# Will this change to a Trainium2 kernel pass its check?

The kernel runs 3 model parts in a row (lintf, moonenc, read2) on the 8 cores of one Trainium2 chip. It is written with Tile and Bass and kept as a source tree under src/, which a build step joins into one file. The check builds it, runs it in the instruction-level simulator with the race detector on, and compares the outputs with a reference. The source before the change passes.

## The change

~~~diff
--- a/src/moonenc/config.py
+++ b/src/moonenc/config.py
@@ -8,5 +8,6 @@
 ROW = 64
 PE_A, AC_A, DV_A, PO_A = 5, 5, 12, 3
 PE_B, AC_B, DV_B = 4, 1, 5
-PE_C, AC_C, DV_C, PO_C = 9, 6, 9, 1
+PE_C, AC_C, DV_C, PO_C = 9, 8, 8, 5
+SECOND = (7, 0)
 
--- a/src/moonenc/mlp.py
+++ b/src/moonenc/mlp.py
@@ -1,4 +1,4 @@
-from src.common import banks, mm, warm
+from src.common import banks, mm, norm, warm
 from src.common.names import AF, OP, P
 from src.common.stream import RING
 from src.moonenc import config as C
@@ -7,33 +7,49 @@
 def wait_load(K, name):
     n = N["m." + name]
     K.pe.wait_ge(K.ring[n % RING], 16 * (n // RING + 1))
+def in_two(K, n, *ready):
+    pool, M, T = K.pool, K.m, K.mm
+    hi, lo = M.xs[n]
+    for semaphore, count in ready:
+        pool.wait_ge(semaphore, count)
+    pool.tensor_copy(hi[:], M.x[:]).then_inc(T.poC, 1)
+    pool.wait_ge(T.poC, 2 + 2 * n)
+    pool.tensor_tensor(lo[:], M.x[:], hi[:], OP.subtract).then_inc(T.poC, 1)
+def opened(K, n):
+    K.pe.wait_ge(K.mm.poC, 3 + 2 * n)
+    return [(K.c.ident[: C.OWN, : C.OWN], x[:]) for x in K.m.xs[n]]
 def merge(K, l, meanwhile):
-    pe, dve, M, T = K.pe, K.dve, K.m, K.mm
-    pe0, dv0 = l * C.PE_C, l * C.DV_C
+    pe, act, dve, M, T = K.pe, K.act, K.dve, K.m, K.mm
+    pe0, ac0, dv0 = l * C.PE_C, l * C.AC_C, l * C.DV_C
+    acc = banks.bank(K.pairs, 1)[: C.OWN, : C.D]
+    if l == 0:
+        pe.wait_ge(K.lm.y, 1)
+    mm.chain(pe, acc, [(K.c.ident[: C.OWN, : C.OWN], M.x0)] if l == 0 else opened(K, 1), stop=False)
     pe.wait_ge(T.land_mix[l], 16)
     x = M.mixA[:].rearrange("p s e -> p (s e)").rearrange("p (c b) -> p b c", b=4)
     for n in range(2):
         out = banks.half(K.pairs, 6 * n)
         mm.turn(pe, K.c.ident, [(out[: C.KP, b * C.OWN : (b + 1) * C.OWN], x[:, 2 * n + b, :]) for b in range(2)]).then_inc(T.peC, 1)
-    for n, engine in enumerate((dve, K.act)):
+    for n, engine in enumerate((dve, act)):
         src, dst = banks.half(K.pairs, 6 * n)[: C.KP, : 2 * C.OWN], M.mT[:, 2 * n : 2 * n + 2, :].rearrange("p b t -> p (b t)")
         engine.wait_ge(T.peC, pe0 + n + 1)
         if n == 0:
             dve.tensor_copy(dst, src).then_inc(T.dvC, 1)
         else:
-            K.act.activation(dst, src, AF.Copy).then_inc(T.acC, 1)
+            act.activation(dst, src, AF.Copy).then_inc(T.acC, 1)
     wait_load(K, f"wo{l}")
-    warm.spin(pe, K.c.ident, banks.bank(K.pairs, 1), 1)
     pe.wait_ge(T.dvC, dv0 + 1)
-    pe.wait_ge(T.acC, l * C.AC_C + 1)
-    acc = banks.bank(K.pairs, 1)[: C.OWN, : C.D]
-    mm.chain(pe, acc, [(M.mT[:, b, :], M.w["o"][:, b, :]) for b in range(C.KB)]).then_inc(T.peC, 1)
+    pe.wait_ge(T.acC, ac0 + 1)
+    mm.chain(pe, acc, [(M.mT[:, b, :], M.w["o"][:, b, :]) for b in range(C.KB)], start=False).then_inc(T.peC, 1)
     dve.wait_ge(T.peC, pe0 + 3)
-    dve.tensor_tensor(M.x[:], acc, M.x0 if l == 0 else M.x[:], OP.add).then_inc(T.dvC, 1)
-    dve.wait_ge(T.dvC, dv0 + 2)
+    norm.moments(dve, M.st, acc, C.D).then_inc(T.dvC, 1)
+    act.wait_ge(T.dvC, dv0 + 2)
+    act.activation(M.x[:], acc, AF.Copy).then_inc(T.acC, 1)
     meanwhile()
-    normed.rows(K, M.x[:], T.dvC, T.poC, l * C.PO_C, dv0 + 2)
-    normed.turned(K, M.hM, C.GAIN + 2 * l + 1, 1, T.peC, T.acC, T.dvC, pe0 + 3, l * C.AC_C + 1, dv0 + 2)
+    normed.rows(K, M.x[:], T.dvC, T.poC, l * C.PO_C, dv0 + 1, (T.acC, ac0 + 2))
+    if l == 0:
+        in_two(K, 0, (T.acC, ac0 + 2))
+    normed.turned(K, M.hM, C.GAIN + 2 * l + 1, 1, T.peC, T.acC, T.dvC, pe0 + 3, ac0 + 2, dv0 + 1)
 def hidden(K, l):
     pe, act, M, T = K.pe, K.act, K.m, K.mm
     for name in (f"up{l}0", f"up{l}1", f"b_up{l}"):
@@ -45,7 +61,7 @@
         for n in range(count):
             for b in normed.ORDER:
                 if m + n == 0:
-                    normed.wait_block(K, b, T.acC, T.dvC, l * C.AC_C + 1, l * C.DV_C + 2)
+                    normed.wait_block(K, b, T.acC, T.dvC, l * C.AC_C + 2, l * C.DV_C + 1)
                 k = C.KP + (b == C.KB - 1)
                 w = M.up[:k, b, :].rearrange("p (c m) -> p m c", m=C.HB)[:, m + n, :]
                 out = acc[:, n * C.OWN : (n + 1) * C.OWN]
@@ -58,18 +74,25 @@
     act.preload_act_table(AF.Exp)
 def second(K, l):
     pe, dve, M, T = K.pe, K.dve, K.m, K.mm
-    acc = banks.bank(K.pairs, 0)[: C.OWN, : C.D]
+    acc = banks.bank(K.pairs, C.SECOND[l])[: C.OWN, : C.D]
     row = slice(C.ROW, C.ROW + 1)
     wait_load(K, "b_dn")
     mm.chain(pe, acc, [(K.c.ones[row, : C.OWN], K.c.rows[row, l * C.D : (l + 1) * C.D])], stop=False)
+    if l == 0:
+        mm.chain(pe, acc, opened(K, 0), start=False, stop=False)
     for n in range(2):
         wait_load(K, f"dn{l}{n}")
     m = 0
     for g, count in enumerate(C.UP):
-        pe.wait_ge(T.acC, l * C.AC_C + 4 + g)
+        pe.wait_ge(T.acC, l * C.AC_C + 5 + g)
         last = mm.chain(pe, acc, [(M.hid[:, m + n, :], M.dn[:, m + n, :]) for n in range(count)], start=False, stop=g == 2)
         m += count
     last.then_inc(T.peC, 1)
     dve.wait_ge(T.peC, l * C.PE_C + 9)
-    dve.tensor_tensor(M.x[:] if l == 0 else M.y[:], acc, M.x[:], OP.add).then_inc(T.dvC, 1)
+    if l:
+        dve.tensor_tensor(M.y[:], acc, M.x[:], OP.add).then_inc(T.dvC, 1)
+def kept(K):
+    K.act.wait_ge(K.mm.dvA, C.DV_A + 3)
+    K.act.activation(K.m.x[:], banks.bank(K.pairs, C.SECOND[0])[: C.OWN, : C.D], AF.Copy).then_inc(K.mm.acC, 1)
+    in_two(K, 1, (K.mm.acC, C.AC_C), (K.lm.out_b, 16 * 2))
 
--- a/src/moonenc/normed.py
+++ b/src/moonenc/normed.py
@@ -1,18 +1,16 @@
 from src.common import banks, mm, norm
 from src.common.names import AF, OP
 from src.moonenc import config as C
-def rows(K, x, dv, po, po0, dv0, meanwhile=None):
+def rows(K, x, dv, po, po0, dv0, ready):
     dve, pool, M = K.dve, K.pool, K.m
     var = M.mv[:, 1:2]
-    norm.moments(dve, M.st, x, C.D).then_inc(dv, 1)
     dve.wait_ge(dv, dv0 + 1)
     dve.bn_aggr(M.mv[:], M.st[:]).then_inc(dv, 1)
     dve.wait_ge(dv, dv0 + 2)
     dve.tensor_scalar(var, var, C.EPS, None, OP.add).then_inc(dv, 1)
     pool.wait_ge(dv, dv0 + 3)
     norm.inverse(pool, M.rstd[:], var, K.c.half[: C.OWN]).then_inc(po, 1)
-    if meanwhile:
-        meanwhile()
+    dve.wait_ge(*ready)
     dve.wait_ge(po, po0 + 1)
     norm.center(dve, M.xh[:], x, M.mv[:, 0:1], M.rstd[:]).then_inc(dv, 1)
 def centered(K, x, dv, po, dv0):
--- a/src/moonenc/plan.py
+++ b/src/moonenc/plan.py
@@ -10,6 +10,7 @@
         z = Zone(nc, "wo", "m")
         self.qkvA = z.put("qkvA", [P, 6, 156], BF, at=12288)
         self.mixA = z.put("mixA", [OWN, 8, 52], BF)
+        late = z.put("hi1", [OWN, D], BF, at=8448), z.put("lo1", [OWN, D], BF)
         z = Zone(nc, "keep", "m", span=21696)
         self.x0 = y[:, :D]
         self.x = z.put("x", [OWN, D], F32)
@@ -21,6 +22,9 @@
         self.kT = z.put("kT", [P, 768], BF)
         self.tmp = z.put("tmp", [OWN, 4, 2, 8, 16], F32)
         z.at -= 4096
+        at = z.at
+        self.xs = [(z.put("hi0", [OWN, D], BF), z.put("lo0", [OWN, D], BF)), late]
+        z.at = at
         self.pr = z.put("pr", [P, 2, 768], BF)
         self.pT = z.put("pT", [P, 2, 6, P], BF)
         self.mix = z.put("mix", [P, 6, 52], BF)
--- a/src/moonenc/program.py
+++ b/src/moonenc/program.py
@@ -21,9 +21,15 @@
         e.wait_ge(T.vec, 6)
     fill.wait_all(K, K.pe, WINDOWS[0].stop)
     for l in range(2):
-        K.dve.wait_ge(K.lm.y if l == 0 else T.dvC, 1 if l == 0 else C.DV_C)
-        normed.centered(K, M.x0 if l == 0 else M.x[:], T.dvA, T.poA, l * C.DV_A)
+        x = M.x0
+        if l == 0:
+            K.dve.wait_ge(K.lm.y, 1)
+        else:
+            x = banks.bank(K.pairs, C.SECOND[0])[: C.OWN, : C.D]
+        normed.centered(K, x, T.dvA, T.poA, l * C.DV_A)
         project.scaled(K, l)
+        if l:
+            mlp.kept(K)
         if l == 0:
             late.window(K, LC.LATE_WINDOWS[0])
             spin(4, 2)
@@ -43,6 +49,7 @@
             fill.free(K)
             fill.window(K, WINDOWS[3])
             fill.wait_all(K, K.pe, WINDOWS[3].stop)
+            K.pe.wait_ge(T.acC, C.AC_C)
         attend.run(K, l)
         if l == 0:
             late.window(K, LC.LATE_WINDOWS[2])
--- a/src/read2/config.py
+++ b/src/read2/config.py
@@ -6,7 +6,7 @@
 _WINDOWS = (
     ((5, "act"), (6, "dve"), (5, "act")),
     ((2, "act"), (3, "dve"), (2, "act")),
-    ((5, "act"), (7, "act")),
+    ((5, "act"), (6, "act")),
     ((5, "act"), (7, "act"), (6, "act"), (5, "dve"), (7, "dve"), (6, "dve")),
     ((5, "act"), (7, "act"), (6, "act"), (5, "act")),
     ((5, "act"), (7, "act"), (6, "act"), (4, "dve"), (5, "dve"), (7, "dve")),
--- a/src/read2/program.py
+++ b/src/read2/program.py
@@ -4,7 +4,7 @@
 def enter(K):
     def spin(count):
         warm.spin(K.pe, K.c.ident, banks.bank(K.pairs, 3), count)
-    K.dve.wait_ge(K.mm.dvC, 18)
+    K.dve.wait_ge(K.mm.dvC, 15)
     mlp.enter(K)
     fill.window(K, WINDOWS[5])
     spin(3)
~~~

## Review

The change moves the residual of the middle encoder into PSUM and into bf16 hi and lo tiles. What is the order of the whole middle encoder in src/moonenc/program.py, and which waits stand around merge and second?

~~~text
$ cat -n src/moonenc/program.py | sed -n '1,59p'
1	from src.common import banks, warm
2	from src.lintf import config as LC
3	from src.lintf import late
4	from src.moonenc import attend, mlp, normed, project
5	from src.moonenc import config as C
6	from src.read2 import fill
7	from src.read2.config import WINDOWS
8	def prepare(K):
9	    K.pool.memset(K.m.hM[96:, 3, :], 1.0).then_inc(K.mm.vec, 1)
10	    for n, t in enumerate((K.m.qT, K.m.kT)):
11	        K.pool.wait_ge(K.mm.vec, 3 + n)
12	        K.pool.memset(t[:], 0.0).then_inc(K.mm.vec, 1)
13	def run(K):
14	    M, T = K.m, K.mm
15	    def spin(bank, count):
16	        warm.spin(K.pe, K.c.ident, banks.bank(K.pairs, bank), count)
17	    for n, sends in (("ready", 1), ("mix", 1), ("h", 4), ("p", 4)):
18	        K.pool.wait_ge(getattr(K.lm, "out_" + n), 16 * sends)
19	    K.pool.sem_inc(T.vec, 1)
20	    for e in (K.pe, K.act, K.dve):
21	        e.wait_ge(T.vec, 6)
22	    fill.wait_all(K, K.pe, WINDOWS[0].stop)
23	    for l in range(2):
24	        K.dve.wait_ge(K.lm.y if l == 0 else T.dvC, 1 if l == 0 else C.DV_C)
25	        normed.centered(K, M.x0 if l == 0 else M.x[:], T.dvA, T.poA, l * C.DV_A)
26	        project.scaled(K, l)
27	        if l == 0:
28	            late.window(K, LC.LATE_WINDOWS[0])
29	            spin(4, 2)
30	        else:
31	            fill.window(K, WINDOWS[2])
32	            spin(4, 1)
33	        normed.turned(K, M.hT, C.GAIN + 2 * l, 0, T.peA, T.acA, T.dvA, l * C.PE_A, l * C.AC_A, l * C.DV_A, rows=3)
34	        spin(4, 2)
35	        project.sums(K, l)
36	        project.turn_by_position(K, l)
37	        if l == 0:
38	            late.window(K, LC.LATE_WINDOWS[1])
39	            spin(0, 6)
40	            late.send(K, 0)
41	            late.wait_all(K, K.pe, LC.LATE_WINDOWS[1].stop)
42	        else:
43	            fill.free(K)
44	            fill.window(K, WINDOWS[3])
45	            fill.wait_all(K, K.pe, WINDOWS[3].stop)
46	        attend.run(K, l)
47	        if l == 0:
48	            late.window(K, LC.LATE_WINDOWS[2])
49	            fill.window(K, WINDOWS[1])
50	            mlp.merge(K, l, lambda: (late.window(K, LC.LATE_WINDOWS[3]), spin(0, 5), fill.wait_all(K, K.pe, WINDOWS[1].stop)))
51	            late.send(K, 1)
52	            late.wait_all(K, K.pe, 12)
53	        else:
54	            late.total(K, 1)
55	            spin(0, 3)
56	            mlp.merge(K, l, lambda: (fill.window(K, WINDOWS[4]), spin(0, 2), K.pe.wait_ge(K.lm.y, 3)))
57	            fill.wait_all(K, K.pe, WINDOWS[4].stop)
58	        mlp.hidden(K, l)
59	        mlp.second(K, l)
~~~

The change to src/moonenc/mlp.py is printed only as a diff, so its unchanged lines are partly hidden. What do hidden and second in that file wait for and increment, line by line?

~~~text
$ cat -n src/moonenc/mlp.py | sed -n '1,74p'
1	from src.common import banks, mm, warm
2	from src.common.names import AF, OP, P
3	from src.common.stream import RING
4	from src.moonenc import config as C
5	from src.moonenc import normed
6	from src.order import N
7	def wait_load(K, name):
8	    n = N["m." + name]
9	    K.pe.wait_ge(K.ring[n % RING], 16 * (n // RING + 1))
10	def merge(K, l, meanwhile):
11	    pe, dve, M, T = K.pe, K.dve, K.m, K.mm
12	    pe0, dv0 = l * C.PE_C, l * C.DV_C
13	    pe.wait_ge(T.land_mix[l], 16)
14	    x = M.mixA[:].rearrange("p s e -> p (s e)").rearrange("p (c b) -> p b c", b=4)
15	    for n in range(2):
16	        out = banks.half(K.pairs, 6 * n)
17	        mm.turn(pe, K.c.ident, [(out[: C.KP, b * C.OWN : (b + 1) * C.OWN], x[:, 2 * n + b, :]) for b in range(2)]).then_inc(T.peC, 1)
18	    for n, engine in enumerate((dve, K.act)):
19	        src, dst = banks.half(K.pairs, 6 * n)[: C.KP, : 2 * C.OWN], M.mT[:, 2 * n : 2 * n + 2, :].rearrange("p b t -> p (b t)")
20	        engine.wait_ge(T.peC, pe0 + n + 1)
21	        if n == 0:
22	            dve.tensor_copy(dst, src).then_inc(T.dvC, 1)
23	        else:
24	            K.act.activation(dst, src, AF.Copy).then_inc(T.acC, 1)
25	    wait_load(K, f"wo{l}")
26	    warm.spin(pe, K.c.ident, banks.bank(K.pairs, 1), 1)
27	    pe.wait_ge(T.dvC, dv0 + 1)
28	    pe.wait_ge(T.acC, l * C.AC_C + 1)
29	    acc = banks.bank(K.pairs, 1)[: C.OWN, : C.D]
30	    mm.chain(pe, acc, [(M.mT[:, b, :], M.w["o"][:, b, :]) for b in range(C.KB)]).then_inc(T.peC, 1)
31	    dve.wait_ge(T.peC, pe0 + 3)
32	    dve.tensor_tensor(M.x[:], acc, M.x0 if l == 0 else M.x[:], OP.add).then_inc(T.dvC, 1)
33	    dve.wait_ge(T.dvC, dv0 + 2)
34	    meanwhile()
35	    normed.rows(K, M.x[:], T.dvC, T.poC, l * C.PO_C, dv0 + 2)
36	    normed.turned(K, M.hM, C.GAIN + 2 * l + 1, 1, T.peC, T.acC, T.dvC, pe0 + 3, l * C.AC_C + 1, dv0 + 2)
37	def hidden(K, l):
38	    pe, act, M, T = K.pe, K.act, K.m, K.mm
39	    for name in (f"up{l}0", f"up{l}1", f"b_up{l}"):
40	        wait_load(K, name)
41	    warm.spin(pe, K.c.ident, banks.bank(K.pairs, 6), 2)
42	    m = 0
43	    for g, count in enumerate(C.UP):
44	        acc = banks.bank(K.pairs, 4 + g)
45	        for n in range(count):
46	            for b in normed.ORDER:
47	                if m + n == 0:
48	                    normed.wait_block(K, b, T.acC, T.dvC, l * C.AC_C + 1, l * C.DV_C + 2)
49	                k = C.KP + (b == C.KB - 1)
50	                w = M.up[:k, b, :].rearrange("p (c m) -> p m c", m=C.HB)[:, m + n, :]
51	                out = acc[:, n * C.OWN : (n + 1) * C.OWN]
52	                last = pe.matmul(out, w, M.hM[:k, b, :], start=b == 0, stop=b == 3, skip_group_check=True)
53	        last.then_inc(T.peC, 1)
54	        act.wait_ge(T.peC, l * C.PE_C + 6 + g)
55	        dst = M.hid[:, m : m + count, :].rearrange("p m t -> p (m t)")
56	        act.activation(dst, acc[:, : count * C.OWN], AF.Gelu_apprx_tanh).then_inc(T.acC, 1)
57	        m += count
58	    act.preload_act_table(AF.Exp)
59	def second(K, l):
60	    pe, dve, M, T = K.pe, K.dve, K.m, K.mm
61	    acc = banks.bank(K.pairs, 0)[: C.OWN, : C.D]
62	    row = slice(C.ROW, C.ROW + 1)
63	    wait_load(K, "b_dn")
64	    mm.chain(pe, acc, [(K.c.ones[row, : C.OWN], K.c.rows[row, l * C.D : (l + 1) * C.D])], stop=False)
65	    for n in range(2):
66	        wait_load(K, f"dn{l}{n}")
67	    m = 0
68	    for g, count in enumerate(C.UP):
69	        pe.wait_ge(T.acC, l * C.AC_C + 4 + g)
70	        last = mm.chain(pe, acc, [(M.hid[:, m + n, :], M.dn[:, m + n, :]) for n in range(count)], start=False, stop=g == 2)
71	        m += count
72	    last.then_inc(T.peC, 1)
73	    dve.wait_ge(T.peC, l * C.PE_C + 9)
74	    dve.tensor_tensor(M.x[:] if l == 0 else M.y[:], acc, M.x[:], OP.add).then_inc(T.dvC, 1)
~~~

The change moves the moments call of rows out and adds a ready argument. What do centered, turned and wait_block in src/moonenc/normed.py wait for and increment?

~~~text
$ cat -n src/moonenc/normed.py | sed -n '1,49p'
1	from src.common import banks, mm, norm
2	from src.common.names import AF, OP
3	from src.moonenc import config as C
4	def rows(K, x, dv, po, po0, dv0, meanwhile=None):
5	    dve, pool, M = K.dve, K.pool, K.m
6	    var = M.mv[:, 1:2]
7	    norm.moments(dve, M.st, x, C.D).then_inc(dv, 1)
8	    dve.wait_ge(dv, dv0 + 1)
9	    dve.bn_aggr(M.mv[:], M.st[:]).then_inc(dv, 1)
10	    dve.wait_ge(dv, dv0 + 2)
11	    dve.tensor_scalar(var, var, C.EPS, None, OP.add).then_inc(dv, 1)
12	    pool.wait_ge(dv, dv0 + 3)
13	    norm.inverse(pool, M.rstd[:], var, K.c.half[: C.OWN]).then_inc(po, 1)
14	    if meanwhile:
15	        meanwhile()
16	    dve.wait_ge(po, po0 + 1)
17	    norm.center(dve, M.xh[:], x, M.mv[:, 0:1], M.rstd[:]).then_inc(dv, 1)
18	def centered(K, x, dv, po, dv0):
19	    dve, pool, M = K.dve, K.pool, K.m
20	    mean, var = M.mv[:, 0:1], M.mv[:, 1:2]
21	    norm.moments(dve, M.st, x, C.D).then_inc(dv, 1)
22	    dve.wait_ge(dv, dv0 + 1)
23	    dve.bn_aggr(M.mv[:], M.st[:]).then_inc(dv, 1)
24	    dve.wait_ge(dv, dv0 + 2)
25	    dve.tensor_scalar(M.xh[:], x, mean, None, OP.subtract).then_inc(dv, 1)
26	    dve.tensor_scalar(var, var, C.EPS, None, OP.add).then_inc(dv, 1)
27	    pool.wait_ge(dv, dv0 + 4)
28	    norm.inverse(pool, M.rstd[:], var, K.c.half[: C.OWN]).then_inc(po, 1)
29	def turned(K, out, gain, pair, pe, ac, dv, pe0, ac0, dv0, rows=4):
30	    x = K.m.xh[:].rearrange("p (c b) -> p b c", b=4)
31	    K.pe.wait_ge(dv, dv0 + rows)
32	    for n in range(2):
33	        bank = banks.half(K.pairs, 2 * pair + n)
34	        pairs = [(bank[: C.KP, b * C.OWN : (b + 1) * C.OWN], x[:, 2 * n + b, :]) for b in range(2)]
35	        mm.turn(K.pe, K.c.ident, pairs).then_inc(pe, 1)
36	    for n, engine, mark in ((0, K.dve, dv), (1, K.act, ac)):
37	        bank = banks.half(K.pairs, 2 * pair + n)
38	        engine.wait_ge(pe, pe0 + n + 1)
39	        for b in range(2):
40	            src, dst = bank[: C.KP, b * C.OWN : (b + 1) * C.OWN], out[: C.KP, 2 * n + b, :]
41	            at = gain + 4 * (2 * n + b)
42	            g = K.c.cols[: C.KP, at : at + 1]
43	            if n == 0:
44	                K.dve.tensor_scalar(dst, src, g, None, OP.mult).then_inc(mark, 1)
45	            else:
46	                K.act.activation(dst, src, AF.Copy, scale=g).then_inc(mark, 1)
47	ORDER = (0, 2, 1, 3)
48	def wait_block(K, b, ac, dv, ac0, dv0):
49	    K.pe.wait_ge(dv if b < 2 else ac, dv0 + 5 + b if b < 2 else ac0 + b - 1)
~~~

src/moonenc/program.py imports src/moonenc/project.py, which follows centered. Which banks and engines does it use for layer one, and does it touch bank 7 before kept reads it?

~~~text
$ cat -n src/moonenc/project.py | sed -n '1,56p'
1	from src.common import banks, exchange
2	from src.common.names import AF, OP
3	from src.common.stream import RING
4	from src.moonenc import config as C
5	from src.moonenc import normed
6	from src.order import N
7	def tables(K):
8	    pool, c, M = K.pool, K.c, K.mm
9	    for n in ("cos", "sin"):
10	        pool.wait_ge(K.ring[N["m." + n] % RING], 16 * (N["m." + n] // RING + 1))
11	    pool.tensor_scalar(c.turn[:, 0], c.turn_raw[:], C.SCALE, None, OP.mult).then_inc(M.vec, 1)
12	    pool.tensor_copy(c.turn[:, 1], c.turn_raw[:]).then_inc(M.vec, 1)
13	def scaled(K, l):
14	    pool, M, po, base = K.pool, K.m, K.mm.poA, l * C.PO_A
15	    pool.wait_ge(po, base + 1)
16	    pool.wait_ge(K.mm.vec, 2)
17	    pool.tensor_scalar(M.turn[:], K.c.turn[:], M.rstd[:], None, OP.mult).then_inc(po, 1)
18	    pool.tensor_scalar(M.rq[:], M.rstd[:], C.SCALE, None, OP.mult).then_inc(po, 1)
19	def sums(K, l):
20	    pe, M, T = K.pe, K.m, K.mm
21	    for n, name in enumerate("qkv"):
22	        load = N[f"m.w{name}{l}"]
23	        pe.wait_ge(K.ring[load % RING], 16 * (load // RING + 1))
24	        out = banks.bank(K.pairs, 2 + n)[: C.OWN, : C.D]
25	        for b in normed.ORDER:
26	            if n == 0:
27	                normed.wait_block(K, b, T.acA, T.dvA, l * C.AC_A, l * C.DV_A)
28	            last = pe.matmul(out, M.hT[:, b, :], M.w[name][:, b, :], start=b == 0, stop=b == 3)
29	        last.then_inc(T.peA, 1)
30	def turn_by_position(K, l):
31	    act, dve, pool, M, T = K.act, K.dve, K.pool, K.m, K.mm
32	    pe0, ac0, dv0 = l * C.PE_A, l * C.AC_A, l * C.DV_A
33	    qk = K.pairs[1][: C.OWN, :, : C.D].rearrange("p t (h e) -> p t h e", e=C.E)
34	    for e in (act, dve):
35	        e.wait_ge(T.poA, (l + 1) * C.PO_A)
36	    for n, factor in enumerate((M.rq, M.rstd)):
37	        act.wait_ge(T.peA, pe0 + 3 + n)
38	        act.activation(M.qkv[:, :, n, 32:], qk[:, n, :, 32:], AF.Copy, scale=factor[:]).then_inc(T.acA, 1)
39	    v = banks.bank(K.pairs, 4)[: C.OWN, : C.D].rearrange("p (h e) -> p h e", e=C.E)
40	    act.wait_ge(T.peA, pe0 + 5)
41	    act.activation(M.qkv[:, :, 2, :], v, AF.Copy, scale=M.rstd[:]).then_inc(T.acA, 1)
42	    out = getattr(T, f"out_qkv{l}")
43	    pool.wait_ge(T.acA, ac0 + 5)
44	    exchange.scatter(pool, M.qkvA[:, :, 104:], M.qkv[:, :, 2, :], T.land_v[l], out, "R (i r) S c -> S (R r) i c", r=16)
45	    src = qk[:, :, :, :32].rearrange("p t h (m two) -> p two t h m", two=2)
46	    dst = M.qkv[:, :, 0:2, :32].rearrange("p h t (m two) -> p two t h m", two=2)
47	    cos, sin = (M.turn[:, :, n, :].unsqueeze(2).to_broadcast([C.OWN, 2, 8, 16]) for n in range(2))
48	    dve.wait_ge(T.acA, ac0 + 4)
49	    for n, (part, table) in enumerate(((0, cos), (1, sin), (1, cos), (0, sin))):
50	        dve.tensor_tensor(M.tmp[:, n], src[:, part], table, OP.mult).then_inc(T.dvA, 1)
51	    for n, op in enumerate((OP.subtract, OP.add)):
52	        dve.wait_ge(T.dvA, dv0 + 8 + 2 * n)
53	        dve.tensor_tensor(dst[:, n], M.tmp[:, 2 * n], M.tmp[:, 2 * n + 1], op).then_inc(T.dvA, 1)
54	    pool.wait_ge(T.dvA, dv0 + 12)
55	    src = M.qkv[:, :, 0:2, :].rearrange("p h t e -> p h (t e)")
56	    exchange.scatter(pool, M.qkvA[:, :, :104], src, T.land_qkv[l], out, "R (i r) S c -> S (R r) i c", r=16)
~~~

The change alters one entry of the windows in src/read2/config.py from bank 7 to bank 6. What does the rest of that file say of banks and of the order of the windows?

~~~text
$ cat -n src/read2/config.py | sed -n '1,20p'
1	D, WIDE, EXTRA, HID, OWN, EPS = 576, 416, 160, 192, 16, 1e-6
2	KB, KP = 6, 96
3	GROUPS, TILES = 6, 8
4	HALF = 288
5	SLOT = (1, 2, 3, 0, 4, 5)
6	_WINDOWS = (
7	    ((5, "act"), (6, "dve"), (5, "act")),
8	    ((2, "act"), (3, "dve"), (2, "act")),
9	    ((5, "act"), (7, "act")),
10	    ((5, "act"), (7, "act"), (6, "act"), (5, "dve"), (7, "dve"), (6, "dve")),
11	    ((5, "act"), (7, "act"), (6, "act"), (5, "act")),
12	    ((5, "act"), (7, "act"), (6, "act"), (4, "dve"), (5, "dve"), (7, "dve")),
13	    ((6, "act"), (7, "dve"), (6, "act")),
14	    ((6, "act"), (7, "act"), (4, "dve")),
15	)
16	_BLOCKS = [(g, b) for g in range(6) for b in range(4)]
17	UNITS = _BLOCKS[:12] + [(0, 4), (1, 4), (2, 4)] + _BLOCKS[12:16] + [(3, 4)] + _BLOCKS[16:20] + [(4, 4)] + _BLOCKS[20:] + [(5, 4)]
18	FILL = sum(_WINDOWS, ())
19	_ENDS = [sum(map(len, _WINDOWS[: n + 1])) for n in range(len(_WINDOWS))]
20	WINDOWS = [range(end - len(w), end) for w, end in zip(_WINDOWS, _ENDS)]
~~~

src/moonenc/program.py imports src/read2/fill.py, which issues the windows. How does it use the bank numbers and which waits guard the reuse of a bank?

~~~text
$ cat -n src/read2/fill.py | sed -n '1,46p'
1	from src.common import banks, gaps, mm
2	from src.common.names import AF, P
3	from src.common.stream import RING
4	from src.read2 import config as C
5	from src.order import N
6	def wait_all(K, engine, units):
7	    engine.wait_ge(K.rm.fd, gaps.count(C.FILL, units, "dve"))
8	    engine.wait_ge(K.rm.fa, gaps.count(C.FILL, units, "act"))
9	def free(K):
10	    K.pool.wait_ge(K.lm.out_b, 16 * 2)
11	    K.pool.sem_inc(K.mm.vec, 1)
12	    for e in (K.act, K.dve):
13	        e.wait_ge(K.mm.vec, 7)
14	def turns(K, units):
15	    pe, R = K.pe, K.r
16	    for u in units:
17	        g, b = C.UNITS[u]
18	        for w in gaps.before(C.FILL, u):
19	            by = C.FILL[w][1]
20	            pe.wait_ge(K.rm.fd if by == "dve" else K.rm.fa, gaps.count(C.FILL, w + 1, by))
21	        load = N[f"r.tab{g}"]
22	        pe.wait_ge(K.ring[load % RING], 16 * (load // RING + 1))
23	        out = banks.half(K.pairs, C.FILL[u][0])
24	        if b < 4:
25	            pairs = [(out[:, t * P : (t + 1) * P], R.tab[:, g * C.TILES + t, b * P : (b + 1) * P]) for t in range(C.TILES)]
26	        else:
27	            pairs = [(out[64 * (t // 4) : 64 * (t // 4) + 64, (t % 4) * P : (t % 4 + 1) * P], R.tab[:, g * C.TILES + t, 512:]) for t in range(C.TILES)]
28	        mm.turn(pe, K.c.ident, pairs).then_inc(K.rm.fp, 1)
29	def out(K, units, engine):
30	    R = K.r
31	    for u in units:
32	        if C.FILL[u][1] != engine:
33	            continue
34	        g, b = C.UNITS[u]
35	        src = banks.half(K.pairs, C.FILL[u][0])
36	        dst, src = (R.tabT[:, C.SLOT[g], b, :], src) if b < 4 else (R.tab4[:, g, :], src[:, :512])
37	        if engine == "dve":
38	            K.dve.wait_ge(K.rm.fp, u + 1)
39	            K.dve.tensor_copy(dst, src).then_inc(K.rm.fd, 1)
40	        else:
41	            K.act.wait_ge(K.rm.fp, u + 1)
42	            K.act.activation(dst, src, AF.Copy).then_inc(K.rm.fa, 1)
43	def window(K, units):
44	    turns(K, units)
45	    out(K, units, "act")
46	    out(K, units, "dve")
~~~

The fill waits through gaps.before and gaps.count, whose code has not been printed. How do these in src/common/gaps.py choose the earlier units, now that one unit moves from bank 7 to bank 6?

~~~text
$ cat -n src/common/gaps.py | sed -n '1,4p'
1	def count(table, units, engine):
2	    return sum(e == engine for _, e in table[:units])
3	def before(table, u):
4	    return [w for w in range(u) if table[w][0] == table[u][0]][-1:]
~~~

The hazards are the dvC, acC and poC counts under the new strides, bank 7 lifetime and the lowered readout wait. Which lines of src/ name dvC or DV_C?

~~~text
$ grep -rnE 'dvC|DV_C' src
src/moonenc/config.py:11:PE_C, AC_C, DV_C, PO_C = 9, 6, 9, 1
src/moonenc/mlp.py:12:    pe0, dv0 = l * C.PE_C, l * C.DV_C
src/moonenc/mlp.py:22:            dve.tensor_copy(dst, src).then_inc(T.dvC, 1)
src/moonenc/mlp.py:27:    pe.wait_ge(T.dvC, dv0 + 1)
src/moonenc/mlp.py:32:    dve.tensor_tensor(M.x[:], acc, M.x0 if l == 0 else M.x[:], OP.add).then_inc(T.dvC, 1)
src/moonenc/mlp.py:33:    dve.wait_ge(T.dvC, dv0 + 2)
src/moonenc/mlp.py:35:    normed.rows(K, M.x[:], T.dvC, T.poC, l * C.PO_C, dv0 + 2)
src/moonenc/mlp.py:36:    normed.turned(K, M.hM, C.GAIN + 2 * l + 1, 1, T.peC, T.acC, T.dvC, pe0 + 3, l * C.AC_C + 1, dv0 + 2)
src/moonenc/mlp.py:48:                    normed.wait_block(K, b, T.acC, T.dvC, l * C.AC_C + 1, l * C.DV_C + 2)
src/moonenc/mlp.py:74:    dve.tensor_tensor(M.x[:] if l == 0 else M.y[:], acc, M.x[:], OP.add).then_inc(T.dvC, 1)
src/moonenc/plan.py:37:NAMES = ("peA", "acA", "dvA", "poA", "peB", "acB", "dvB", "sc", "mx", "ex", "tn", "evd", "eva", "va", "peC", "acC", "dvC", "poC", "vec")
src/moonenc/program.py:24:        K.dve.wait_ge(K.lm.y if l == 0 else T.dvC, 1 if l == 0 else C.DV_C)
src/read2/plan.py:54:NAMES = ("pe", "ac", "dv", "po", "fp", "fd", "fa", "sc", "mx", "ex", "tn", "ev", "va", "tot", "acc", "peC", "acC", "dvC", "sent")
src/read2/program.py:7:    K.dve.wait_ge(K.mm.dvC, 18)
src/read2/combine.py:9:    dve.tensor_reduce(least, minus, AX.X, OP.min).then_inc(T.dvC, 1)
src/read2/combine.py:10:    act.wait_ge(T.dvC, 1)
src/read2/combine.py:13:    dve.scalar_tensor_tensor(R.cs[:], R.cf[:], 1.0, sums, OP.mult, OP.mult, accum_out=total).then_inc(T.dvC, 1)
src/read2/combine.py:14:    dve.wait_ge(T.dvC, 2)
src/read2/combine.py:15:    dve.reciprocal(total, total).then_inc(T.dvC, 1)
src/read2/combine.py:16:    dve.wait_ge(T.dvC, 3)
src/read2/combine.py:17:    dve.tensor_scalar(R.cs[:], R.cf[:], total, None, OP.mult).then_inc(T.dvC, 1)
src/read2/combine.py:18:    dve.wait_ge(T.dvC, 4)
src/read2/combine.py:21:    dve.tensor_tensor(R.wide[:], R.cs[:].unsqueeze(2).to_broadcast(shape), one.unsqueeze(1).to_broadcast(shape), OP.mult).then_inc(T.dvC, 1)
src/read2/combine.py:22:    pe.wait_ge(T.dvC, 5)
src/read2/combine.py:26:    dve.tensor_copy(R.mixer[:], out).then_inc(T.dvC, 1)
src/read2/combine.py:29:    pe.wait_ge(T.dvC, 6)
src/read2/combine.py:37:            dve.tensor_copy(R.fin[:, at], acc).then_inc(T.dvC, 1)
src/read2/combine.py:41:    pool.wait_ge(T.dvC, 7)
~~~

The changed merge calls norm.moments itself and lets one increment follow it. Does moments in src/common/norm.py, or inverse or center, carry any increment of its own, or return more than one instruction?

~~~text
$ cat -n src/common/norm.py | sed -n '1,13p'
1	from src.common.names import AF, OP
2	def moments(dve, st, x, width, chunk=512):
3	    for n, at in enumerate(range(0, width, chunk)):
4	        last = dve.bn_stats(st[:, n, :], x[:, at : min(at + chunk, width)])
5	    return last
6	def inverse(pool, out, var, half):
7	    return pool.tensor_tensor(out, var, half, OP.pow)
8	def center(dve, out, x, mean, rstd):
9	    return dve.tensor_scalar(out, x, mean, rstd, OP.subtract, OP.mult)
10	def minus(dve, out, mean, rstd):
11	    return dve.scalar_tensor_tensor(out, mean, -1.0, rstd, OP.mult, OP.mult)
12	def center_act(act, out, x, nmr, rstd):
13	    return act.activation(out, x, AF.Identity, bias=nmr, scale=rstd)
~~~

No hidden increment exists: the dvC grep and the listing of normed.py together give nine increments per layer before the change, and the diff leaves seven for layer zero. Who else calls rows, and does anything in src/ raise a semaphore by sem_inc or clear one, so that dvC could reach nine before the layer-one chain?

~~~text
$ grep -rnE 'sem_inc|sem_clear|then_inc\(dv|then_inc\(mark|normed\.|rows\(K' src
src/schedule.py:43:    K.sp.sem_inc(K.gone, 1)
src/schedule.py:67:        K.pool.sem_inc(K.end, 1)
src/schedule.py:75:        K.sp.sem_inc(K.gone2, 1)
src/schedule.py:79:        K.pool.sem_inc(K.end2, 1)
src/moonenc/mlp.py:35:    normed.rows(K, M.x[:], T.dvC, T.poC, l * C.PO_C, dv0 + 2)
src/moonenc/mlp.py:36:    normed.turned(K, M.hM, C.GAIN + 2 * l + 1, 1, T.peC, T.acC, T.dvC, pe0 + 3, l * C.AC_C + 1, dv0 + 2)
src/moonenc/mlp.py:46:            for b in normed.ORDER:
src/moonenc/mlp.py:48:                    normed.wait_block(K, b, T.acC, T.dvC, l * C.AC_C + 1, l * C.DV_C + 2)
src/moonenc/project.py:25:        for b in normed.ORDER:
src/moonenc/project.py:27:                normed.wait_block(K, b, T.acA, T.dvA, l * C.AC_A, l * C.DV_A)
src/moonenc/normed.py:4:def rows(K, x, dv, po, po0, dv0, meanwhile=None):
src/moonenc/normed.py:7:    norm.moments(dve, M.st, x, C.D).then_inc(dv, 1)
src/moonenc/normed.py:9:    dve.bn_aggr(M.mv[:], M.st[:]).then_inc(dv, 1)
src/moonenc/normed.py:11:    dve.tensor_scalar(var, var, C.EPS, None, OP.add).then_inc(dv, 1)
src/moonenc/normed.py:17:    norm.center(dve, M.xh[:], x, M.mv[:, 0:1], M.rstd[:]).then_inc(dv, 1)
src/moonenc/normed.py:21:    norm.moments(dve, M.st, x, C.D).then_inc(dv, 1)
src/moonenc/normed.py:23:    dve.bn_aggr(M.mv[:], M.st[:]).then_inc(dv, 1)
src/moonenc/normed.py:25:    dve.tensor_scalar(M.xh[:], x, mean, None, OP.subtract).then_inc(dv, 1)
src/moonenc/normed.py:26:    dve.tensor_scalar(var, var, C.EPS, None, OP.add).then_inc(dv, 1)
src/moonenc/normed.py:44:                K.dve.tensor_scalar(dst, src, g, None, OP.mult).then_inc(mark, 1)
src/moonenc/normed.py:46:                K.act.activation(dst, src, AF.Copy, scale=g).then_inc(mark, 1)
src/moonenc/program.py:19:    K.pool.sem_inc(T.vec, 1)
src/moonenc/program.py:25:        normed.centered(K, M.x0 if l == 0 else M.x[:], T.dvA, T.poA, l * C.DV_A)
src/moonenc/program.py:33:        normed.turned(K, M.hT, C.GAIN + 2 * l, 0, T.peA, T.acA, T.dvA, l * C.PE_A, l * C.AC_A, l * C.DV_A, rows=3)
src/read2/readout.py:4:def rows(K):
src/read2/readout.py:99:    rows(K)
src/read2/fill.py:11:    K.pool.sem_inc(K.mm.vec, 1)
src/lintf/norm1.py:18:def rows(K):
src/lintf/program.py:16:    norm1.rows(K)
~~~

The grep showed no increment of mm.dvC besides those already read, and no sem_clear. What does the check report for the changed kernel?

## Verdict

1. The change drops two dvC increments of layer zero: the add into x in merge and the add in second, which now runs for l=1 alone.
2. Layer zero then gives dvC: mT copy 1, moments 2, bn_aggr 3, epsilon 4, center 5, two gains in turned 6 and 7. The grep of dvC, and of sem_inc and sem_clear, shows no other source for mm.dvC. The old sum was 9, equal to DV_C=9.
3. The new DV_C is 8, so in layer one dv0=8. The mT copy raises dvC to 8, while PE waits for dv0+1=9 before its wo chain. DVE next waits for peC 9+3=12, which that chain gives. Neither can move. The readout wait of 15=7+7+1 also fits a stride of 7.
4. Counts of the others fit: acC 1+1+2+3+1=8, poC 1+2+2=5.
5. Bank 7: PE's window 3 waits on fa of window 2 for bank 5, and ACT runs kept before that copy, so it is ordered.
6. The deadlock weighs most.

Forecast: deadlock.

## The check

~~~text
tile_stack_lintf_moonenc_read2.py: 41 modules, 1814 lines
E   concourse.bass_interp.DeadlockException: Deadlock detected!
Core 4 deadlocked waiting for Sem178 (m_dvC), sem=8 is_ge 12 in I-2266
Core 4 deadlocked waiting for Sem178 (m_dvC), sem=8 is_ge 9 in I-2201
Core 4 deadlocked waiting for Sem176 (m_peC), sem=11 is_ge 12 in I-2207
Core 4 deadlocked waiting for Sem178 (m_dvC), sem=8 is_ge 10 in I-2209
Core 4 deadlocked waiting for Sem220 (r_land_y0), sem=0 is_ge 16 in I-2636
(cores stuck: [0, 1, 2, 3, 4, 5, 6, 7]; every core's waits and its program are in check.log)
1 failed
~~~

## Finding the cause

The check reports m_dvC at 8 against a wait for 9 and m_peC at 11 against a wait for 12, on core 4. In the changed src/moonenc, which lines use DV_C or name mm.dvC, so that a stride of 7 can be checked at each use?

~~~text
$ grep -rnE 'DV_C|T\.dvC|mm\.dvC|dv0' src/moonenc
src/moonenc/config.py:11:PE_C, AC_C, DV_C, PO_C = 9, 8, 8, 5
src/moonenc/mlp.py:23:    pe0, ac0, dv0 = l * C.PE_C, l * C.AC_C, l * C.DV_C
src/moonenc/mlp.py:37:            dve.tensor_copy(dst, src).then_inc(T.dvC, 1)
src/moonenc/mlp.py:41:    pe.wait_ge(T.dvC, dv0 + 1)
src/moonenc/mlp.py:45:    norm.moments(dve, M.st, acc, C.D).then_inc(T.dvC, 1)
src/moonenc/mlp.py:46:    act.wait_ge(T.dvC, dv0 + 2)
src/moonenc/mlp.py:49:    normed.rows(K, M.x[:], T.dvC, T.poC, l * C.PO_C, dv0 + 1, (T.acC, ac0 + 2))
src/moonenc/mlp.py:52:    normed.turned(K, M.hM, C.GAIN + 2 * l + 1, 1, T.peC, T.acC, T.dvC, pe0 + 3, ac0 + 2, dv0 + 1)
src/moonenc/mlp.py:64:                    normed.wait_block(K, b, T.acC, T.dvC, l * C.AC_C + 2, l * C.DV_C + 1)
src/moonenc/mlp.py:93:        dve.tensor_tensor(M.y[:], acc, M.x[:], OP.add).then_inc(T.dvC, 1)
src/moonenc/project.py:32:    pe0, ac0, dv0 = l * C.PE_A, l * C.AC_A, l * C.DV_A
src/moonenc/project.py:52:        dve.wait_ge(T.dvA, dv0 + 8 + 2 * n)
src/moonenc/project.py:54:    pool.wait_ge(T.dvA, dv0 + 12)
src/moonenc/normed.py:4:def rows(K, x, dv, po, po0, dv0, ready):
src/moonenc/normed.py:7:    dve.wait_ge(dv, dv0 + 1)
src/moonenc/normed.py:9:    dve.wait_ge(dv, dv0 + 2)
src/moonenc/normed.py:11:    pool.wait_ge(dv, dv0 + 3)
src/moonenc/normed.py:16:def centered(K, x, dv, po, dv0):
src/moonenc/normed.py:20:    dve.wait_ge(dv, dv0 + 1)
src/moonenc/normed.py:22:    dve.wait_ge(dv, dv0 + 2)
src/moonenc/normed.py:25:    pool.wait_ge(dv, dv0 + 4)
src/moonenc/normed.py:27:def turned(K, out, gain, pair, pe, ac, dv, pe0, ac0, dv0, rows=4):
src/moonenc/normed.py:29:    K.pe.wait_ge(dv, dv0 + rows)
src/moonenc/normed.py:46:def wait_block(K, b, ac, dv, ac0, dv0):
src/moonenc/normed.py:47:    K.pe.wait_ge(dv if b < 2 else ac, dv0 + 5 + b if b < 2 else ac0 + b - 1)
~~~

The grep of src/moonenc shows the uses there, and the readout wait lies outside it. Does check.log hold a warning on tensors left out of done besides the deadlock?

~~~text
$ grep -rnE '[Ww]arn|leaves out|left out|drain|Race|Sem178.*is_ge' check.log
1:WARNING: tile_critical section (traced at src/schedule.py:60) still waits and drains, because done= leaves out timed_kernel/m_hi0_156, timed_kernel/m_lo0_157, timed_kernel/m_hi1_146, timed_kernel/m_lo1_147
18: Core 4 deadlocked waiting for Sem178 (m_dvC), sem=8 is_ge 12 in instruction I-2266
19: Core 4 deadlocked waiting for Sem178 (m_dvC), sem=8 is_ge 9 in instruction I-2201
21: Core 4 deadlocked waiting for Sem178 (m_dvC), sem=8 is_ge 10 in instruction I-2209
239: Core 6 deadlocked waiting for Sem178 (m_dvC), sem=8 is_ge 12 in instruction I-2266
240: Core 6 deadlocked waiting for Sem178 (m_dvC), sem=8 is_ge 9 in instruction I-2201
242: Core 6 deadlocked waiting for Sem178 (m_dvC), sem=8 is_ge 10 in instruction I-2209
276: Core 2 deadlocked waiting for Sem178 (m_dvC), sem=8 is_ge 12 in instruction I-2266
277: Core 2 deadlocked waiting for Sem178 (m_dvC), sem=8 is_ge 9 in instruction I-2201
279: Core 2 deadlocked waiting for Sem178 (m_dvC), sem=8 is_ge 10 in instruction I-2209
553: Core 1 deadlocked waiting for Sem178 (m_dvC), sem=8 is_ge 12 in instruction I-2266
554: Core 1 deadlocked waiting for Sem178 (m_dvC), sem=8 is_ge 9 in instruction I-2201
556: Core 1 deadlocked waiting for Sem178 (m_dvC), sem=8 is_ge 10 in instruction I-2209
2997: Core 7 deadlocked waiting for Sem178 (m_dvC), sem=8 is_ge 12 in instruction I-2266
2998: Core 7 deadlocked waiting for Sem178 (m_dvC), sem=8 is_ge 9 in instruction I-2201
3000: Core 7 deadlocked waiting for Sem178 (m_dvC), sem=8 is_ge 10 in instruction I-2209
3357: Core 3 deadlocked waiting for Sem178 (m_dvC), sem=8 is_ge 12 in instruction I-2266
3358: Core 3 deadlocked waiting for Sem178 (m_dvC), sem=8 is_ge 9 in instruction I-2201
3360: Core 3 deadlocked waiting for Sem178 (m_dvC), sem=8 is_ge 10 in instruction I-2209
3910: Core 0 deadlocked waiting for Sem178 (m_dvC), sem=8 is_ge 12 in instruction I-2266
3911: Core 0 deadlocked waiting for Sem178 (m_dvC), sem=8 is_ge 9 in instruction I-2201
3913: Core 0 deadlocked waiting for Sem178 (m_dvC), sem=8 is_ge 10 in instruction I-2209
4985: Core 5 deadlocked waiting for Sem178 (m_dvC), sem=8 is_ge 12 in instruction I-2266
4986: Core 5 deadlocked waiting for Sem178 (m_dvC), sem=8 is_ge 9 in instruction I-2201
4988: Core 5 deadlocked waiting for Sem178 (m_dvC), sem=8 is_ge 10 in instruction I-2209
6182:WARNING  concourse:_compat.py:1116 tile_critical section (traced at src/schedule.py:60) still waits and drains, because done= leaves out timed_kernel/m_hi0_156, timed_kernel/m_lo0_157, timed_kernel/m_hi1_146, timed_kernel/m_lo1_147
~~~

The grep of src/moonenc shows DV_C used in mlp.py lines 23 and 64 as a stride, each multiplied by l, and check.log shows a warning that done leaves out hi0, lo0, hi1 and lo1, so the section still waits and drains; that is likely not the cause of this deadlock. Does a stride of 7 let the check pass?

The message names m_dvC at 8 with a PE wait for 9 (mlp.py line 41, dv0+1), and m_peC at 11 with a wait for 12 by the DVE, which likely stands ahead of the layer-one moments on line 45. In layer zero dvC rises by 7: mT copy, moments, bn_aggr, epsilon, center and two gains of turned. The change removed the add of merge and, for l=0, the add of second, yet set DV_C to 8 in config.py line 11. So dv0=8 in layer one, the mT copy brings the count to 8, PE waits for 9 and never runs the wo chain that gives peC 12, and DVE waits for that chain.

~~~diff
--- a/src/moonenc/config.py
+++ b/src/moonenc/config.py
@@ -8,6 +8,6 @@
 ROW = 64
 PE_A, AC_A, DV_A, PO_A = 5, 5, 12, 3
 PE_B, AC_B, DV_B = 4, 1, 5
-PE_C, AC_C, DV_C, PO_C = 9, 8, 8, 5
+PE_C, AC_C, DV_C, PO_C = 9, 8, 7, 5
 SECOND = (7, 0)
 
~~~

With DV_C at 7, dv0 is 7 in layer one, the mT copy gives 8 = dv0+1, and the readout wait for 15 matches 7+7+1. The deadlock should go and the check likely pass, with the warning about the left-out hi and lo tiles still printed.

~~~text
tile_stack_lintf_moonenc_read2.py: 41 modules, 1814 lines
Relative error of output 0 in the simulator: 3.095e-03
Relative error of output 1 in the simulator: 3.558e-03
Relative error of output 2 in the simulator: 9.160e-03
1 passed
~~~

## Why

In the changed src/moonenc, layer zero raises m_dvC seven times: the mT copy, moments, bn_aggr, the epsilon add, center and two gains in turned. The adds that merge and, for layer zero, second made before are gone, yet config.py set DV_C to 8. In layer one the mT copy therefore brings m_dvC to 8, while PE in merge waits for dv0+1 = 9 before its wo chain; DVE waits for m_peC 12, which that chain would supply. The run printed m_dvC at 8 against 9 and m_peC at 11 against 12. Changing DV_C alone to 7 made the check pass, which isolates the stride. In these sources, DV_C equal to layer zero's count of m_dvC increments held (9 before the change, 7 after the fix), and 8 against seven increments deadlocked.

Read before the verdict: src/moonenc/program.py:1-59, src/moonenc/mlp.py:1-74, src/moonenc/normed.py:1-49, src/moonenc/project.py:1-56, src/read2/config.py:1-20, src/read2/fill.py:1-46, src/common/gaps.py:1-4, src/common/norm.py:1-13.
